# Will this change to a Trainium2 kernel pass its check?

The kernel runs 3 model parts in a row (bertb, ebf, cerebras) on the 8 cores of one Trainium2 chip. It is written with Tile and Bass and kept as a source tree under src/, which a build step joins into one file. The check builds it, runs it in the instruction-level simulator with the race detector on, and compares the outputs with a reference. The source before the change passes.

## The change

~~~diff
--- a/src/bertb/attend.py
+++ b/src/bertb/attend.py
@@ -19,7 +19,7 @@
         nc.tensor.wait_ge(att["mx"], j - 1)
     for b in range(2):
         key = 640 * half + 320 * b
-        op = nc.tensor.matmul(banks[:, b, 0:320], k.t[f"q{head}"][0:64, q : q + m], k.t[f"k{head}"][0:64, key : key + 320], start=True, stop=True)
+        op = nc.tensor.matmul(banks[:, b, 0:320], k.t[f"q{head}"][:, q : q + m], k.t[f"k{head}"][:, key : key + 320], start=True, stop=True)
     op.then_inc(att["sc"], 1)
     nc.vector.wait_ge(att["sc"], j + 1)
     nc.vector.tensor_reduce(k.t["pm"][0:m, j % 8 : j % 8 + 1], banks[:, :, 0:320], AX.XY, ALU.max).then_inc(att["mx"], 1)
@@ -109,7 +109,8 @@
     nc, s = k.nc, k.s
     nc.tensor.wait_ge(s.act, n.act)
     nc.tensor.wait_ge(s.dve, n.dve)
-    nc.tensor.wait_ge(s.pool, n.pool)
+    nc.tensor.wait_ge(s.pool, 12)
+    nc.scalar.preload_act_table_set("natural_log_exp_and_others")
     nc.scalar.wait_ge(s.pe, n.pe)
     nc.vector.wait_ge(s.pe, n.pe)
     nc.vector.memset(k.t["mixa"][:, T:], 0.0)
@@ -140,6 +141,7 @@
 def windows_of_a(k, n):
     nc, s, t = k.nc, k.s, k.t
     nc.gpsimd.wait_ge(s.att["mv"], 3)
+    nc.gpsimd.wait_ge(s.pool, n.pool)
     send = t["send"][0:64]
     nc.gpsimd.tensor_copy(send[:, :, 0:64], t["mixa"][:, 0:SEG0].rearrange("p (r q) -> p r q", r=8)).then_inc(s.pool, 1)
     segs = windows(t["mixa"], SEG0 - 4, 40).rearrange("p (g r) q -> p g r q", g=3)
--- a/src/bertb/ffn.py
+++ b/src/bertb/ffn.py
@@ -12,6 +12,7 @@
     nc, s, t = k.nc, k.s, k.t
     wo = [k.u[f"bertb_wo{h}"] for h in range(2)]
     nc.tensor.wait_ge(s.first["own"], 64)
+    nc.tensor.wait_ge(s.first["rows0"], 32)
     nc.tensor.wait_ge(s.att["mx"], 2 * 16)
     for i in ORDER:
         m = TILES[i][1]
--- a/src/bertb/load.py
+++ b/src/bertb/load.py
@@ -1,23 +1,23 @@
 from concourse import bass
 from src.bertb.config import D, SEG0, SEGS, WIN
 from src.bertb.plan import B_DOWN, B_O
-from src.common import vec
-def rows_act(k):
+def first_act(k):
     nc, s, rows = k.nc, k.s, k.t["rows0"]
+    for i, name in enumerate(("bertb_w_q", "bertb_w_k", "bertb_w_v")):
+        nc.scalar.dma_start(out=k.t["wraw"][:, i], in_=k.ins[name][:, :].rearrange("(k p) n -> p k n", p=128)).then_inc(s.first["wqkv"], 16)
     for i, name in enumerate(("bertb_b_q", "bertb_b_k", "bertb_b_v")):
         nc.scalar.dma_start(out=rows[0:1, 192 * i : 192 * i + 192], in_=bass.AP(k.ins[name], 0, [[192, 1], [1, 192]])).then_inc(s.first["row"], 16)
-    for col, name in ((B_O, "bertb_b_o"), (B_DOWN, "bertb_b_down")):
-        nc.scalar.dma_start(out=rows[0:1, col : col + D], in_=bass.AP(k.ins[name], 0, [[D, 1], [1, D]])).then_inc(s.first["row"], 16)
-    vec.load(nc, s, k.ins, k.t["vec_rows"])
-    for i, name in enumerate(("bertb_g_m", "bertb_b_m")):
-        nc.scalar.dma_start(out=k.t["gm_bm"][:, i, :], in_=bass.AP(k.ins[name], 0, [[0, 120], [1, D]])).then_inc(s.first["bcast"], 16)
 def first_sync(k):
-    nc, s, x = k.nc, k.s, k.ins["bertb_x"]
-    for i, name in enumerate(("bertb_w_q", "bertb_w_k", "bertb_w_v")):
-        nc.sync.dma_start(out=k.t["wraw"][:, i], in_=k.ins[name][:, :].rearrange("(k p) n -> p k n", p=128)).then_inc(s.first["wqkv"], 16)
-    tiles = x[:, :].rearrange("(t p) d -> p t d", p=128)
+    nc, s = k.nc, k.s
+    tiles = k.ins["bertb_x"][:, :].rearrange("(t p) d -> p t d", p=128)
     for i in range(5):
         nc.sync.dma_start(out=k.t["xs"][:, 2 * i : 2 * i + 2, :], in_=tiles[:, 2 * i : 2 * i + 2, :]).then_inc(s.first[f"x{i}"], 16)
+def rows_sync(k):
+    nc, s = k.nc, k.s
+    for col, name in ((B_O, "bertb_b_o"), (B_DOWN, "bertb_b_down")):
+        nc.sync.dma_start(out=k.t["rows0"][0:1, col : col + D], in_=bass.AP(k.ins[name], 0, [[D, 1], [1, D]])).then_inc(s.first["rows0"], 16)
+    for i, name in enumerate(("bertb_g_m", "bertb_b_m")):
+        nc.sync.dma_start(out=k.t["gm_bm"][:, i, :], in_=bass.AP(k.ins[name], 0, [[0, 120], [1, D]])).then_inc(s.first["bcast"], 16)
 def own_sync(k, pid):
     nc, s, x, own, pad = k.nc, k.s, k.ins["bertb_x"], k.t["own"], k.dram["xpad"]
     last = SEG0 + 256 * (SEGS - 1) - 4
--- a/src/bertb/output.py
+++ b/src/bertb/output.py
@@ -8,7 +8,4 @@
         for g in range(3):
             row = 512 + 256 * g + 32 * rank
             to_rank0(out[row : row + 32, :], y0[40 * g + 4 : 40 * g + 36, 1, :], "out0")
-        if rank == 0:
-            k.nc.gpsimd.wait_ge(k.s.rx["out0"], SENDS * sum(exchange.engines(r) for r in range(8)))
-        k.nc.gpsimd.wait_ge(k.s.tx, exchange.ARRIVED + SENDS * exchange.engines(rank))
 
--- a/src/bertb/plan.py
+++ b/src/bertb/plan.py
@@ -10,11 +10,11 @@
         ("xT", [128, 6, PAD], BF16, 15360),
         ("wraw", [128, 3, 6, 192], BF16, 30816),
         ("wab", [128, 3, 6, 128], BF16, 37728),
-        ("ka", [65, T], BF16, 42336),
-        ("kb", [65, T], BF16, 44896),
-        ("qa", [65, T], BF16, 47456),
+        ("ka", [128, T], BF16, 42336),
+        ("kb", [128, T], BF16, 44896),
+        ("qa", [128, T], BF16, 47456),
         ("qbn", [64, PAD], BF16, 50016),
-        ("qb", [65, 8 * HALF], BF16, 52608),
+        ("qb", [128, 8 * HALF], BF16, 52608),
         ("vab", [128, 10, 2, 128], BF16, 54080),
         ("recv", [128, 8, LOC], BF16, 59200),
         ("rows0", [1, 2496], BF16, 62144),
--- a/src/bertb/project.py
+++ b/src/bertb/project.py
@@ -3,27 +3,35 @@
 from src.bertb.plan import AB, RAW
 from src.common.types import ACT, ALU
 CHUNKS = ((0, 512), (512, 512), (1024, 256))
-SELECT = 16
+SELECT = 12
+def frames(k, n):
+    nc, s, t = k.nc, k.s, k.t
+    nc.gpsimd.wait_ge(s.pool, n.pool)
+    for name in ("qa", "ka", "kb", "qb"):
+        nc.gpsimd.memset(t[name][64:128, :], 0.0).then_inc(s.pool, 1)
+    nc.gpsimd.wait_ge(s.pool, n.pool + 4)
+    for head in range(2):
+        nc.gpsimd.memset(t["vab"][:, :, head, HEAD:], 1.0).then_inc(s.pool, 1)
+    nc.gpsimd.wait_ge(s.pool, n.pool + 6)
+    for name in ("ka", "kb"):
+        nc.gpsimd.memset(t[name][64:65, :], 1.0).then_inc(s.pool, 1)
+    return n._replace(pool=n.pool + 8)
 def select(k, n):
     nc, s, t = k.nc, k.s, k.t
     h, not_h = 0, 1
-    nc.vector.memset(t["ka"][64:65, :], 1.0).then_inc(s.dve, 1)
-    nc.vector.memset(t["kb"][64:65, :], 1.0).then_inc(s.dve, 1)
-    for head in range(2):
-        nc.vector.memset(t["vab"][:, :, head, HEAD:], 1.0).then_inc(s.dve, 1)
     raw = t["rows0"][0:1, RAW:AB].rearrange("p (i c) -> p i c", i=3)
     ab = t["rows0"][0:1, AB : AB + 384].rearrange("p (i c) -> p i c", i=3)
     par = t["par"]
     pairs = [(t["wab"][:, i], t["wraw"][:, i], 128) for i in range(3)] + [(ab, raw, 1)]
     nc.vector.wait_ge(s.dve, n.dve)
     nc.vector.wait_ge(s.first["wqkv"], 48)
-    nc.vector.wait_ge(s.first["row"], 80)
+    nc.vector.wait_ge(s.first["row"], 48)
     for out, src, p in pairs:
         nc.vector.tensor_scalar(out[:, :, 0:64], src[:, :, 0:64], par[0:p, not_h : not_h + 1], None, ALU.mult).then_inc(s.dve, 1)
     for out, src, p in pairs:
         nc.vector.tensor_copy(out[:, :, 64:128], src[:, :, 64:128]).then_inc(s.dve, 1)
     for i, (out, src, p) in enumerate(pairs):
-        nc.vector.wait_ge(s.dve, n.dve + 5 + i)
+        nc.vector.wait_ge(s.dve, n.dve + 1 + i)
         nc.vector.scalar_tensor_tensor(out[:, :, 0:64], src[:, :, 128:192], par[0:p, h : h + 1], out[:, :, 0:64], ALU.mult, ALU.add).then_inc(s.dve, 1)
     return n._replace(dve=n.dve + SELECT)
 def transposes(k, n, lo, hi):
@@ -47,7 +55,7 @@
 def groups_before(i):
     return i + 3 * (i // 4)
 def evacs(i):
-    return i // 2 + 1 + 3 * (i // 4)
+    return i // 2 + 1 + 3 * (i // 4) + (SELECT if i % 2 == 0 and i >= 4 else 0)
 def chunk(k, n, c):
     nc, s, t = k.nc, k.s, k.t
     lo, size = CHUNKS[c]
@@ -57,14 +65,14 @@
         g = 3 * c + j
         bank = 4 + g % 4
         pe = n.pe + done + g + 1
-        before = n._replace(act=n.act + done // 2 + g, dve=n.dve + done // 2 + g)
+        before = n._replace(act=n.act + done // 2 + g, dve=n.dve + SELECT + done // 2 + g)
         if j == 0:
             nc.tensor.wait_ge(s.act, before.act)
             nc.tensor.wait_ge(s.dve, before.dve)
         elif g >= 4:
             was = n.act + min(4 * ((g - 4) // 3) + 4, 10) // 2 + g - 3
             nc.tensor.wait_ge(s.act, was)
-            nc.tensor.wait_ge(s.dve, was - n.act + n.dve)
+            nc.tensor.wait_ge(s.dve, was - n.act + n.dve + SELECT)
         if j < 2:
             w = 1 - j
             ps = k.arena.bank(bank, 128, size)
@@ -94,11 +102,12 @@
             nc.scalar.copy(out[64:128], v[64:128]).then_inc(s.act, 1)
 def emit(k, n):
     k.nc.tensor.wait_ge(k.s.pool, 4)
-    k.nc.tensor.wait_ge(k.s.dve, n.dve)
     for c in range(3):
         transposes(k, n, 4 * c, min(4 * c + 4, 10))
+        if c == 0:
+            select(k, n._replace(dve=n.dve + 2))
         chunk(k, n, c)
-    return n._replace(pe=n.pe + 19, act=n.act + 14, dve=n.dve + 14)
+    return n._replace(pe=n.pe + 19, act=n.act + 14, dve=n.dve + 14 + SELECT)
 def half_of_b(k, n):
     nc, s, par = k.nc, k.s, k.t["par"]
     nc.vector.memset(k.t["qbn"][:, T:], 0.0).then_inc(s.dve, 1)
--- a/src/cerebras/output.py
+++ b/src/cerebras/output.py
@@ -1,13 +1,10 @@
 from src.cerebras.config import COLS
 from src.common import exchange
 SENDS = 2
-def send(k, n, sent):
+def send(k, n):
     k.nc.gpsimd.wait_ge(k.s.dve, n.dve)
     k.nc.gpsimd.wait_ge(k.s.act, n.act)
     for rank, to_rank0 in exchange.arms(k):
         for i in range(2):
             to_rank0(k.dram["y2"][128 * i : 128 * i + 128, COLS * rank : COLS * rank + COLS], k.t["y2"][:, i, :], "out2")
-        if rank == 0:
-            k.nc.gpsimd.wait_ge(k.s.rx["out2"], SENDS * sum(exchange.engines(r) for r in range(8)))
-        k.nc.gpsimd.wait_ge(k.s.tx, sent(rank) + SENDS * exchange.engines(rank))
 
--- a/src/cerebras/plan.py
+++ b/src/cerebras/plan.py
@@ -24,7 +24,7 @@
             ("qb_raw", [128, T], BF16, 12448),
             ("qb2", [128, 128], BF16, 12960),
             ("vc", [128, 2, T], BF16, 13216),
-            ("mask", [128, 3, T], BF16, 74048),
+            ("mask", [128, 3, T], BF16, 28320),
             ("prob2", [128, 3, T], BF16, 14240),
             ("prob2T", [128, 3, 2, 128], BF16, 15776),
             ("mix_own", [128, 384], BF16, 17312),
--- a/src/common/consts.py
+++ b/src/common/consts.py
@@ -17,8 +17,9 @@
             ("stat", [128, 32], F32, 3968),
         ],
     )
+def load_id(nc, s, t):
+    nc.sync.dma_start(out=t["pid"][:], in_=bass.AP(nc.partition_id_tensor, 0, [[0, 128], [1, 1]])).then_inc(s.first["pid"], 16)
 def emit(nc, s, n, t):
-    nc.sync.dma_start(out=t["pid"][:], in_=bass.AP(nc.partition_id_tensor, 0, [[0, 128], [1, 1]])).then_inc(s.first["pid"], 16)
     nc.vector.memset(t["vec_rows"][:], 0.0).then_inc(s.dve, 1)
     nc.vector.memset(t["ones"][:], 1.0).then_inc(s.dve, 1)
     nc.vector.memset(t["par"][:, 4:5], -0.5).then_inc(s.dve, 1)
--- a/src/common/exchange.py
+++ b/src/common/exchange.py
@@ -13,9 +13,17 @@
         mask = groups.get_dma_mask_from_physical(arm.pa.phys, phys)
         def send(out, in_, sem):
             k.nc.gpsimd.remote_dma(
-                out_ap=out, in_ap=in_, remote_sem=k.s.rx[sem], local_sem=k.s.tx, pid=to.pnc, routing_id=to.rid, dma_engine_mask=mask
+                out_ap=out, in_ap=in_, remote_sem=k.s.rx[sem], local_sem=k.s.sent, pid=to.pnc, routing_id=to.rid, dma_engine_mask=mask
             )
         yield rank, send
+def finish(k, broadcasts, sends):
+    for arm in k.nc.gpsimd.switch_core_id(n=128):
+        rank = arm.logical % N_CORE
+        if rank == 0:
+            for sem, count in sends:
+                k.nc.gpsimd.wait_ge(k.s.rx[sem], count * sum(engines(r) for r in range(N_CORE)))
+        k.nc.gpsimd.wait_ge(k.s.sent, engines(rank) * sum(count for _, count in sends))
+    k.nc.gpsimd.wait_ge(k.s.tx, ARRIVED * broadcasts)
 def engines(rank):
     return 16 if rank < 4 else 8
 
--- a/src/common/sems.py
+++ b/src/common/sems.py
@@ -10,9 +10,10 @@
     att: dict
     rx: dict
     tx: object
+    sent: object
 ATT = ("sc", "mx", "nm", "rw", "rc", "st", "ex", "av", "mv")
 RX = ("mix0", "key0", "key1", "val0", "val1", "hand", "mix2", "row2", "stat2", "sum2", "out0", "out1", "out2", "seg2")
-FIRST = ("pid", "wqkv", "x0", "x1", "x2", "x3", "x4", "vec", "row", "xpad", "own", "bcast", "pbpad", "row1", "row2", "vec2", "xs2", "ebf_bias0", "ebf_bias1")
+FIRST = ("pid", "wqkv", "x0", "x1", "x2", "x3", "x4", "vec", "row", "rows0", "xpad", "own", "bcast", "pbpad", "row1", "row2", "vec2", "xs2", "ebf_bias0", "ebf_bias1")
 def alloc(tc):
     new = tc.alloc_semaphore
     return Sems(
@@ -25,5 +26,6 @@
         att={k: new(f"att_{k}") for k in ATT},
         rx={k: new(f"rx_{k}") for k in RX},
         tx=new("tx"),
+        sent=new("sent"),
     )
 
--- a/src/common/vec.py
+++ b/src/common/vec.py
@@ -16,11 +16,11 @@
         c += n
     raise KeyError(name)
 def load(nc, s, ins, rows):
-    nc.scalar.wait_ge(s.dve, 1)
+    nc.sync.wait_ge(s.dve, 1)
     for name, n in COLUMNS:
         if name and name not in BY_CORE:
             c = column(name)
-            nc.scalar.dma_start(out=rows[c % 128 : c % 128 + n, c // 128, :], in_=bass.AP(ins[name], 0, [[128, n], [1, 128]])).then_inc(
+            nc.sync.dma_start(out=rows[c % 128 : c % 128 + n, c // 128, :], in_=bass.AP(ins[name], 0, [[128, n], [1, 128]])).then_inc(
                 s.first["vec"], 16
             )
 def transpose(nc, s, n, arena, rows, ident, vec, bank):
--- a/src/ebf/gate.py
+++ b/src/ebf/gate.py
@@ -4,13 +4,13 @@
 from src.common.vec import column
 from src.ebf.config import CH, EPS, LOC
 ORDER = tuple(range(12, 24)) + tuple(range(12))
-SUM_AT, SQ_AT = 18, 24
+SUM_AT = 18
 def up(k, n):
     nc, s, t = k.nc, k.s, k.t
     bias = cols(t["vec"], column("ebf_b_in"), 24)
     for i, h in enumerate(ORDER):
         if i == SUM_AT:
-            sum_channels(k, n, t["uT"], 4, n.act + 12)
+            sum_channels(k, n)
             center(k, n)
         w = k.u[f"ebf_in{h // 6}"]
         if h % 6 == 0:
@@ -25,15 +25,12 @@
         nc.scalar.wait_ge(s.pe, n.pe + i + 1 + (i >= SUM_AT))
         dst = t["uT"][:, h - 12, :] if h >= 12 else t["aT"][:, h, :]
         nc.scalar.activation(out=dst, in_=ps, func=ACT.Gelu_apprx_tanh, bias=bias[h]).then_inc(s.act, 1)
-    nc.tensor.wait_ge(s.dve, n.dve + 3)
-    sum_channels(k, n, t["sq"], 5, 0)
     scale(k, n)
-    return n._replace(pe=n.pe + 26, act=n.act + 24, dve=n.dve + 19, pool=n.pool + 1)
-def sum_channels(k, n, x, bank, act):
-    if act:
-        k.nc.tensor.wait_ge(k.s.act, act)
+    return n._replace(pe=n.pe + 27, act=n.act + 24, dve=n.dve + 20, pool=n.pool + 1)
+def sum_channels(k, n):
+    k.nc.tensor.wait_ge(k.s.act, n.act + 12)
     ones = k.t["ones"][:, 0:128]
-    accumulate(k.nc, k.arena.bank(bank, 128, LOC), [(ones, x[:, c, :]) for c in range(12)]).then_inc(k.s.pe, 1)
+    accumulate(k.nc, k.arena.bank(4, 128, LOC), [(ones, k.t["uT"][:, c, :]) for c in range(12)]).then_inc(k.s.pe, 1)
 def everywhere(stat):
     return stat.unsqueeze(1).broadcast_to([128, 12, LOC])
 def center(k, n):
@@ -46,17 +43,25 @@
     nc.vector.tensor_tensor(t["sq"][:], t["cT"][:], t["cT"][:], ALU.mult).then_inc(s.dve, 1)
 def scale(k, n):
     nc, s, t = k.nc, k.s, k.t
+    nc.tensor.wait_ge(s.dve, n.dve + 3)
+    var = k.arena.bank(5, LOC, 1)
+    accumulate(nc, var, [(t["sq"][:, c, :], t["ones"][:, 0:1]) for c in range(12)]).then_inc(s.pe, 1)
     nc.vector.wait_ge(s.pe, n.pe + 26)
-    nc.vector.tensor_scalar(t["mean_g"][:], k.arena.bank(5, 128, LOC), 1.0 / CH, EPS, ALU.mult, ALU.add).then_inc(s.dve, 1)
+    nc.vector.tensor_scalar(t["var_g"][:, 0:1], var, 1.0 / CH, EPS, ALU.mult, ALU.add).then_inc(s.dve, 1)
     nc.gpsimd.wait_ge(s.dve, n.dve + 4)
-    nc.gpsimd.tensor_tensor(t["rstd_g"][:], t["mean_g"][:], t["par"][:, 4:5].broadcast_to([128, LOC]), ALU.pow).then_inc(s.pool, 1)
+    nc.gpsimd.tensor_tensor(t["var_g"][:, 1:2], t["var_g"][:, 0:1], t["par"][0:LOC, 4:5], ALU.pow).then_inc(s.pool, 1)
     nc.vector.wait_ge(s.pool, n.pool + 1)
-    nc.vector.tensor_tensor(t["cT"][:], t["cT"][:], everywhere(t["rstd_g"][:]), ALU.mult).then_inc(s.dve, 1)
+    nc.vector.tensor_scalar(t["diag_g"][:], t["ident"][0:LOC, 0:LOC], t["var_g"][:, 1:2], None, ALU.mult).then_inc(s.dve, 1)
+    nc.tensor.wait_ge(s.dve, n.dve + 5)
+    rstd = k.arena.bank(4, 128, LOC)
+    accumulate(nc, rstd, [(t["ones_f"][0:LOC, :], t["diag_g"][:])]).then_inc(s.pe, 1)
+    nc.vector.wait_ge(s.pe, n.pe + 27)
+    nc.vector.tensor_tensor(t["cT"][:], t["cT"][:], everywhere(rstd), ALU.mult).then_inc(s.dve, 1)
     gain, bias = cols(t["vec"], column("ebf_g_s"), 12), cols(t["vec"], column("ebf_b_s"), 12)
-    nc.vector.wait_ge(s.dve, n.dve + 5)
+    nc.vector.wait_ge(s.dve, n.dve + 6)
     for c in range(12):
         nc.vector.tensor_scalar(t["uT"][:, c, :], t["cT"][:, c, :], gain[c], bias[c], ALU.mult, ALU.add).then_inc(s.dve, 1)
-    nc.vector.wait_ge(s.dve, n.dve + 17)
+    nc.vector.wait_ge(s.dve, n.dve + 18)
     for side, edge in ((2, slice(0, 4)), (3, slice(LOC - 4, LOC))):
         nc.vector.tensor_scalar(t["uT"][:, :, edge], t["uT"][:, :, edge], t["par"][:, side : side + 1], None, ALU.mult).then_inc(s.dve, 1)
 
--- a/src/ebf/hand.py
+++ b/src/ebf/hand.py
@@ -4,6 +4,7 @@
 def emit(k, n):
     nc, s, t = k.nc, k.s, k.t
     m, x = 32, t["y1"][0:32, :]
+    nc.gpsimd.wait_ge(s.tx, 80)
     nc.gpsimd.wait_ge(s.dve, n.dve)
     nc.gpsimd.wait_ge(s.act, n.act)
     exchange.gather(k, k.dram["y1_all"][:, :], x, "seg2", "R p f -> S (R p) f")
--- a/src/ebf/output.py
+++ b/src/ebf/output.py
@@ -1,13 +1,10 @@
 from src.common import exchange
 SENDS = 3
-def send(k, n, sent):
+def send(k, n):
     k.nc.gpsimd.wait_ge(k.s.dve, n.dve)
     k.nc.gpsimd.wait_ge(k.s.act, n.act)
     for rank, to_rank0 in exchange.arms(k):
         for g in range(3):
             row = 256 * g + 32 * rank
             to_rank0(k.dram["y1"][row : row + 32, :], k.t["y1"][32 * g : 32 * g + 32, :], "out1")
-        if rank == 0:
-            k.nc.gpsimd.wait_ge(k.s.rx["out1"], SENDS * sum(exchange.engines(r) for r in range(8)))
-        k.nc.gpsimd.wait_ge(k.s.tx, sent(rank) + SENDS * exchange.engines(rank))
 
--- a/src/ebf/plan.py
+++ b/src/ebf/plan.py
@@ -9,7 +9,7 @@
 PE_VALUES = PE_KEYS + 6
 PE_QUERIES = PE_VALUES + 2
 PE_GATE = PE_QUERIES + 6
-PE_CONV = PE_GATE + 26
+PE_CONV = PE_GATE + 27
 PE_GATE_OUT = PE_CONV + 3
 PE_ATTEND = PE_GATE_OUT + 6
 PE_PROJECT = PE_ATTEND + 2
@@ -34,10 +34,12 @@
             ("cT", [128, 12, LOC], BF16, 15392),
             ("sq", [128, 12, LOC], BF16, 18272),
             ("mean_g", [128, LOC], F32, 21152),
-            ("rstd_g", [128, LOC], F32, 21632),
+            ("var_g", [LOC, 2], F32, 21632),
+            ("diag_g", [LOC, LOC], F32, 27840),
             ("gated", [128, 12, MID], BF16, 22112),
             ("pairT", [128, 12, MID], BF16, 24576),
-            ("mT", [128, 12, OWN], BF16, 27040),
+            ("mT", [128, 12, OWN], BF16, 15392),
+            ("ones_f", [128, 128], F32, 27328),
             ("prob", [128, 2, D], BF16, 29344),
             ("probT", [128, 2, 6, 128], BF16, 32416),
             ("key_all", [128, 8, 6, OWN], BF16, 35648),
@@ -48,15 +50,15 @@
             ("key_own", [128, 6, OWN], BF16, 58496),
             ("value_own", [OWN, D], BF16, 59648),
             ("qT", [128, 6, LOC], BF16, 61184),
-            ("x2", [OWN, D], BF16, 62624),
-            ("xhat2", [OWN, D], BF16, 64160),
-            ("h2T", [128, 6, OWN], BF16, 65696),
-            ("hid1T", [128, 12, OWN], BF16, 66848),
-            ("y1", [OWN, D], BF16, 69152),
-            ("hand_all", [128, 8, 6, 32], BF16, 70688),
-            ("max_sum", [LOC, 24], F32, 73760),
-            ("sel", [LOC, OWN], BF16, 73856),
-            ("ha_own", [128, 6, OWN], BF16, 66848),
+            ("x2", [OWN, D], BF16, 62720),
+            ("xhat2", [OWN, D], BF16, 64256),
+            ("h2T", [128, 6, OWN], BF16, 65792),
+            ("hid1T", [128, 12, OWN], BF16, 66944),
+            ("y1", [OWN, D], BF16, 61184),
+            ("hand_all", [128, 8, 6, 32], BF16, 69248),
+            ("max_sum", [LOC, 24], F32, 27232),
+            ("sel", [LOC, OWN], BF16, 27040),
+            ("ha_own", [128, 6, OWN], BF16, 66944),
             ("xhat3", [32, D], BF16, 54080),
             ("hand_own", [128, 6, 32], BF16, 58496),
         ],
--- a/src/ebf/project.py
+++ b/src/ebf/project.py
@@ -43,6 +43,7 @@
     return n._replace(pe=n.pe + 2, dve=n.dve + 2, act=n.act + 1)
 def send(k, n):
     nc, s, t = k.nc, k.s, k.t
+    nc.gpsimd.wait_ge(s.tx, 16)
     for i in range(2):
         nc.gpsimd.wait_ge(s.dve, n.dve - 3 + i)
         nc.gpsimd.wait_ge(s.act, n.act - 3 + 2 * i)
--- a/src/ebf/taps.py
+++ b/src/ebf/taps.py
@@ -3,6 +3,7 @@
 from src.ebf.config import LOC, own
 def gate(k, n):
     k.nc.gpsimd.wait_ge(k.s.dve, n.dve)
+    k.nc.gpsimd.wait_ge(k.s.pool, n.pool)
     diagonals(k, "dg7", column("ebf_taps"), 7)
     return n._replace(pool=n.pool + 12)
 def merge(k, n):
@@ -12,8 +13,9 @@
     diagonals(k, "dg3", column("ebf_merge_taps"), 3)
     return n._replace(pool=n.pool + 13)
 def select(k, n):
+    k.nc.gpsimd.memset(k.t["ones_f"][:], 1.0).then_inc(k.s.pool, 1)
     k.nc.gpsimd.tensor_copy(k.t["sel"][:].rearrange("p (g q) -> p g q", g=3), own(k.t["ident"][0:LOC, 0:LOC])).then_inc(k.s.pool, 1)
-    return n._replace(pool=n.pool + 1)
+    return n._replace(pool=n.pool + 2)
 def diagonals(k, out, first, taps):
     t, shape = k.t, [128, taps, 128]
     for c in range(12):
--- a/src/schedule.py
+++ b/src/schedule.py
@@ -36,15 +36,17 @@
 def bertb(k, pid):
     nc, s, t = k.nc, k.s, k.t
     n = Counts()
+    consts.load_id(nc, s, t)
+    load.first_act(k)
     load.first_sync(k)
     n = consts.emit(nc, s, n, t)
-    load.rows_act(k)
+    load.rows_sync(k)
     load.own_sync(k, pid)
-    nc.sync.wait_ge(s.dve, 1)
+    vec.load(nc, s, k.ins, t["vec_rows"])
     cer_load.columns(k, pid)
     ebf_load.position_bias(k)
     stream.load(nc, s, [u for u in k.u.values() if u.after <= bertb_plan.PE_OUT])
-    n = project.select(k, n)
+    n = project.frames(k, n)
     n = project.emit(k, n)
     n = project.half_of_b(k, n)
     n = vec.transpose(nc, s, n, k.arena, t["vec_rows"], t["ident"], t["vec"], 0)
@@ -64,14 +66,14 @@
     ffn.up(k, n)
     n = ffn.down(k, before_up)
     n = ffn.norm_m(k, n)
-    output.send(k, n)
+    n = taps.select(k, n)
     return n
 def ebf(k, n, pid):
     n = norm_in.emit(k, n)
-    n = taps.select(k, n)
     n = ebf_project.keys(k, n)
     n = ebf_project.values(k, n)
     ebf_project.send(k, n)
+    output.send(k, n)
     n = ebf_project.queries(k, n)
     n = gate.up(k, n)
     n = conv.taps(k, n)
@@ -86,11 +88,11 @@
     before_up = n
     mlp.up(k, n)
     n = mlp.down(k, before_up)
-    sent = lambda rank: exchange.ARRIVED * 5 + output.SENDS * exchange.engines(rank)
-    ebf_output.send(k, n, sent)
+    n = hand.emit(k, n)
+    ebf_output.send(k, n)
+    return n
+def cerebras(k, n, pid):
     n = cer_load.masks(k, n)
-    return hand.emit(k, n)
-def cerebras(k, n, pid):
     cer_load.residual(k, pid)
     n = cer_project.gains(k, n)
     n = cer_project.emit(k, n)
@@ -100,8 +102,8 @@
     n = cer_mlp.up(k, n)
     n = cer_mlp.down(k, n)
     n = cer_mlp.total(k, n)
-    sent = lambda rank: exchange.ARRIVED * 11 + (output.SENDS + ebf_output.SENDS) * exchange.engines(rank)
-    cer_output.send(k, n, sent)
+    cer_output.send(k, n)
+    exchange.finish(k, 11, (("out0", output.SENDS), ("out1", ebf_output.SENDS), ("out2", cer_output.SENDS)))
 def store(tc, outs, dram):
     nc = tc.nc
     with tc.If(nc.partition_id() == 0):
~~~

## Review

The change moves loads between queues and moves tile offsets in src/ebf/plan.py and src/cerebras/plan.py. In src/bertb/project.py select moves behind the first transposes. How do the waits and counts in src/bertb/project.py run before the change?

~~~text
$ cat -n src/bertb/project.py | sed -n '1,80p'
1	from concourse import bass
2	from src.bertb.config import HEAD, SEG0, T
3	from src.bertb.plan import AB, RAW
4	from src.common.types import ACT, ALU
5	CHUNKS = ((0, 512), (512, 512), (1024, 256))
6	SELECT = 16
7	def select(k, n):
8	    nc, s, t = k.nc, k.s, k.t
9	    h, not_h = 0, 1
10	    nc.vector.memset(t["ka"][64:65, :], 1.0).then_inc(s.dve, 1)
11	    nc.vector.memset(t["kb"][64:65, :], 1.0).then_inc(s.dve, 1)
12	    for head in range(2):
13	        nc.vector.memset(t["vab"][:, :, head, HEAD:], 1.0).then_inc(s.dve, 1)
14	    raw = t["rows0"][0:1, RAW:AB].rearrange("p (i c) -> p i c", i=3)
15	    ab = t["rows0"][0:1, AB : AB + 384].rearrange("p (i c) -> p i c", i=3)
16	    par = t["par"]
17	    pairs = [(t["wab"][:, i], t["wraw"][:, i], 128) for i in range(3)] + [(ab, raw, 1)]
18	    nc.vector.wait_ge(s.dve, n.dve)
19	    nc.vector.wait_ge(s.first["wqkv"], 48)
20	    nc.vector.wait_ge(s.first["row"], 80)
21	    for out, src, p in pairs:
22	        nc.vector.tensor_scalar(out[:, :, 0:64], src[:, :, 0:64], par[0:p, not_h : not_h + 1], None, ALU.mult).then_inc(s.dve, 1)
23	    for out, src, p in pairs:
24	        nc.vector.tensor_copy(out[:, :, 64:128], src[:, :, 64:128]).then_inc(s.dve, 1)
25	    for i, (out, src, p) in enumerate(pairs):
26	        nc.vector.wait_ge(s.dve, n.dve + 5 + i)
27	        nc.vector.scalar_tensor_tensor(out[:, :, 0:64], src[:, :, 128:192], par[0:p, h : h + 1], out[:, :, 0:64], ALU.mult, ALU.add).then_inc(s.dve, 1)
28	    return n._replace(dve=n.dve + SELECT)
29	def transposes(k, n, lo, hi):
30	    nc, s, t = k.nc, k.s, k.t
31	    for i in range(lo, hi):
32	        bank = i % 4
33	        nc.tensor.wait_ge(s.first[f"x{i // 2}"], 16)
34	        if i >= 4:
35	            nc.tensor.wait_ge(s.act if i % 2 else s.dve, (n.act if i % 2 else n.dve) + evacs(i - 4))
36	        for c in range(6):
37	            op = nc.tensor.transpose(k.arena.bank16(bank, 128, 128, 128 * c), t["xs"][:, i, 128 * c : 128 * c + 128], t["ident"][:])
38	        op.then_inc(s.pe, 1)
39	        src = k.arena.bank16(bank, 128, 768).rearrange("p (c q) -> p c q", c=6)
40	        dst = t["xT"][:, :, 128 * i : 128 * i + 128]
41	        if i % 2:
42	            nc.scalar.wait_ge(s.pe, n.pe + groups_before(i) + 1)
43	            nc.scalar.copy(dst, src).then_inc(s.act, 1)
44	        else:
45	            nc.vector.wait_ge(s.pe, n.pe + groups_before(i) + 1)
46	            nc.vector.tensor_copy(dst, src).then_inc(s.dve, 1)
47	def groups_before(i):
48	    return i + 3 * (i // 4)
49	def evacs(i):
50	    return i // 2 + 1 + 3 * (i // 4)
51	def chunk(k, n, c):
52	    nc, s, t = k.nc, k.s, k.t
53	    lo, size = CHUNKS[c]
54	    tiles = size // 128
55	    done = min(4 * c + 4, 10)
56	    for j in range(3):
57	        g = 3 * c + j
58	        bank = 4 + g % 4
59	        pe = n.pe + done + g + 1
60	        before = n._replace(act=n.act + done // 2 + g, dve=n.dve + done // 2 + g)
61	        if j == 0:
62	            nc.tensor.wait_ge(s.act, before.act)
63	            nc.tensor.wait_ge(s.dve, before.dve)
64	        elif g >= 4:
65	            was = n.act + min(4 * ((g - 4) // 3) + 4, 10) // 2 + g - 3
66	            nc.tensor.wait_ge(s.act, was)
67	            nc.tensor.wait_ge(s.dve, was - n.act + n.dve)
68	        if j < 2:
69	            w = 1 - j
70	            ps = k.arena.bank(bank, 128, size)
71	            for c6 in range(6):
72	                nc.tensor.matmul(ps, t["wab"][:, w, c6, :], t["xT"][:, c6, lo : lo + size], start=c6 == 0, stop=False)
73	            nc.tensor.matmul(ps, t["rows0"][0:1, AB + 128 * w : AB + 128 * w + 128], t["ones"][0:1, 0:size], start=False, stop=True).then_inc(s.pe, 1)
74	        else:
75	            for i in range(tiles):
76	                ps = k.arena.bank(bank, 128, 128, 128 * i)
77	                for c6 in range(6):
78	                    nc.tensor.matmul(ps, t["xT"][:, c6, lo + 128 * i : lo + 128 * i + 128], t["wab"][:, 2, c6, :], start=c6 == 0, stop=False)
79	                op = nc.tensor.matmul(ps, t["ones"][0:1, 0:128], t["rows0"][0:1, AB + 256 : AB + 384], start=False, stop=True)
80	            op.then_inc(s.pe, 1)
~~~

Who increments and waits on which semaphore in src/bertb/attend.py, in the part the change does not show?

~~~text
$ cat -n src/bertb/attend.py | sed -n '1,80p'
1	from src.bertb.config import SEG0, T
2	from src.bertb.project import windows
3	from src.common.types import ACT, ALU, AX
4	CHUNKS = (("a", 0, 256), ("a", 256, 512), ("a", 768, 512), ("b", 256, 480), ("b", 0, 256))
5	N_KEY = T // 128
6	N_UNIT = sum(-(-q // 128) for _, _, q in CHUNKS)
7	RING = 4
8	def units(c):
9	    _, q0, nq = CHUNKS[c]
10	    return [(q0 + u, min(128, nq - u)) for u in range(0, nq, 128)]
11	def unit0(c):
12	    return sum(len(units(i)) for i in range(c))
13	def score(k, c, u, half):
14	    nc, att = k.nc, k.s.att
15	    head, (q, m) = CHUNKS[c][0], units(c)[u]
16	    j = 2 * (unit0(c) + u) + half
17	    banks = k.arena.bank(2 * (j % 2), m, 1024).rearrange("p (b x) -> p b x", b=2)
18	    if j >= 2:
19	        nc.tensor.wait_ge(att["mx"], j - 1)
20	    for b in range(2):
21	        key = 640 * half + 320 * b
22	        op = nc.tensor.matmul(banks[:, b, 0:320], k.t[f"q{head}"][0:64, q : q + m], k.t[f"k{head}"][0:64, key : key + 320], start=True, stop=True)
23	    op.then_inc(att["sc"], 1)
24	    nc.vector.wait_ge(att["sc"], j + 1)
25	    nc.vector.tensor_reduce(k.t["pm"][0:m, j % 8 : j % 8 + 1], banks[:, :, 0:320], AX.XY, ALU.max).then_inc(att["mx"], 1)
26	def negate(k, c, u):
27	    nc, att = k.nc, k.s.att
28	    m, g = units(c)[u][1], unit0(c) + u
29	    nc.vector.wait_ge(att["mx"], 2 * g + 2)
30	    if g >= 4:
31	        nc.vector.wait_ge(att["rw"], g - 3)
32	    nc.vector.tensor_reduce(k.t["nm"][0:m, g % 4 : g % 4 + 1], k.t["pm"][0:m, 2 * g % 8 : 2 * g % 8 + 2], AX.X, ALU.max, negate=True).then_inc(att["nm"], 1)
33	def turn(k, c, u):
34	    nc, att = k.nc, k.s.att
35	    m, g = units(c)[u][1], unit0(c) + u
36	    nc.tensor.wait_ge(att["nm"], g + 1)
37	    if u == 0:
38	        nc.tensor.wait_ge(att["rc"], c)
39	    row = k.arena.bank(6, 1, m, 128 * u, row0=64)
40	    nc.tensor.matmul(row, k.t["nm"][0:m, g % 4 : g % 4 + 1], k.t["ident"][0:m, 0:m], start=True, stop=True).then_inc(att["rw"], 1)
41	def row_copy(k, c):
42	    head, q0, nq = CHUNKS[c]
43	    k.nc.scalar.wait_ge(k.s.att["rw"], unit0(c + 1))
44	    k.nc.scalar.copy(k.t[f"q{head}"][64:65, q0 : q0 + nq], k.arena.bank(6, 1, nq, row0=64)).then_inc(k.s.att["rc"], 1)
45	def turned(k, c, i):
46	    nc, att = k.nc, k.s.att
47	    head, q0, nq = CHUNKS[c]
48	    e = N_KEY * c + i
49	    if i == 0:
50	        nc.tensor.wait_ge(att["rc"], c + 1)
51	    if e >= 2:
52	        nc.tensor.wait_ge(att["ex"], e - 1)
53	    nc.tensor.matmul(
54	        k.arena.bank(4 + e % 2, 128, nq), k.t[f"k{head}"][:, 128 * i : 128 * i + 128], k.t[f"q{head}"][:, q0 : q0 + nq], start=True, stop=True
55	    ).then_inc(att["st"], 1)
56	def exponential(k, c, i):
57	    nc, att = k.nc, k.s.att
58	    nq, e = CHUNKS[c][2], N_KEY * c + i
59	    nc.scalar.wait_ge(att["st"], e + 1)
60	    if e >= RING:
61	        nc.scalar.wait_ge(att["av"], e - RING + 1)
62	    nc.scalar.activation(out=k.t["pt"][:, e % RING, 0:nq], in_=k.arena.bank(4 + e % 2, 128, nq), func=ACT.Exp).then_inc(att["ex"], 1)
63	def product(k, c, i):
64	    nc, att = k.nc, k.s.att
65	    head, _, nq = CHUNKS[c]
66	    e = N_KEY * c + i
67	    nc.tensor.wait_ge(att["ex"], e + 1)
68	    if i == 0:
69	        nc.tensor.wait_ge(att["mv"], c)
70	    nc.tensor.matmul(
71	        k.arena.bank(7, 128, nq), k.t["vab"][:, i, "ab".index(head), :], k.t["pt"][:, e % RING, 0:nq], start=i == 0, stop=i == N_KEY - 1
72	    ).then_inc(att["av"], 1)
73	def inverse(k, n, c):
74	    nc, s, att, t = k.nc, k.s, k.s.att, k.t
75	    nq = CHUNKS[c][2]
76	    nc.scalar.wait_ge(att["av"], N_KEY * (c + 1))
77	    if c:
78	        nc.scalar.wait_ge(att["mv"], c)
79	    nc.scalar.activation(out=t["rinv"][:, 0:nq], in_=k.arena.bank(7, 64, nq, row0=64), func=ACT.Ln).then_inc(s.act, 1)
80	    nc.scalar.wait_ge(s.act, n.act + 2 * c + 1)
~~~

Which waits stand in lines 81 to 147 of src/bertb/attend.py, where the change replaces the pool count by 12 and moves a wait to windows_of_a?

~~~text
$ cat -n src/bertb/attend.py | sed -n '81,147p'
81	    nc.scalar.activation(out=t["rinv"][:, 0:nq], in_=t["rinv"][:, 0:nq], func=ACT.Exp, scale=-1.0).then_inc(s.act, 1)
82	def mix(k, n, c):
83	    nc, s, att, t = k.nc, k.s, k.s.att, k.t
84	    head, q0, nq = CHUNKS[c]
85	    num, rinv = k.arena.bank(7, 64, nq), t["rinv"][:, 0:nq]
86	    nc.vector.wait_ge(s.act, n.act + 2 * c + 2)
87	    if head == "a":
88	        nc.vector.tensor_tensor(t["mixa"][:, q0 : q0 + nq], num, rinv, ALU.mult).then_inc(att["mv"], 1)
89	        return
90	    dve = n.dve + 2 * (c - 3)
91	    for half in range(2):
92	        nc.vector.tensor_scalar(t["kept"][:, half, 0:nq], rinv, t["par"][0:64, 1 - half : 2 - half], None, ALU.mult).then_inc(s.dve, 1)
93	    for half in range(2):
94	        nc.vector.wait_ge(s.dve, dve + 1 + half)
95	        out = t["send"][64:128]
96	        if q0 == 0:
97	            out, by = out[:, :, 32 * half : 32 * half + 32], lambda ap: ap.rearrange("p (r q) -> p r q", r=8)
98	        else:
99	            out = out[:, :, 64:].rearrange("p r (g q) -> p g r q", g=3)[:, :, :, 20 * half : 20 * half + 20]
100	            by = lambda ap: ap.rearrange("p (g r q) -> p g r q", g=3, r=8)
101	        op = nc.vector.tensor_tensor(out, by(num), by(t["kept"][:, half, 0:nq]), ALU.mult)
102	    op.then_inc(att["mv"], 1)
103	def items(c):
104	    out = [(score, c, u, half) for u in range(len(units(c))) for half in range(2)]
105	    for u in range(len(units(c))):
106	        out.insert(min(len(out), 2 * u + 4 + u), (turn, c, u))
107	    return out
108	def emit(k, n):
109	    nc, s = k.nc, k.s
110	    nc.tensor.wait_ge(s.act, n.act)
111	    nc.tensor.wait_ge(s.dve, n.dve)
112	    nc.tensor.wait_ge(s.pool, n.pool)
113	    nc.scalar.wait_ge(s.pe, n.pe)
114	    nc.vector.wait_ge(s.pe, n.pe)
115	    nc.vector.memset(k.t["mixa"][:, T:], 0.0)
116	    def run(item):
117	        f, c, u = item[0], item[1], item[2]
118	        f(k, *item[1:])
119	        if f is score and item[3] == 1:
120	            negate(k, c, u)
121	    for item in items(0):
122	        run(item)
123	    row_copy(k, 0)
124	    for c in range(len(CHUNKS)):
125	        ahead = items(c + 1) if c + 1 < len(CHUNKS) else []
126	        turned(k, c, 0)
127	        turned(k, c, 1)
128	        for i in range(N_KEY):
129	            exponential(k, c, i)
130	            for item in ahead[len(ahead) * i // 9 : len(ahead) * (i + 1) // 9] if i < 9 else []:
131	                run(item)
132	            product(k, c, i)
133	            if i + 2 < N_KEY:
134	                turned(k, c, i + 2)
135	            if i == N_KEY - 2 and ahead:
136	                row_copy(k, c + 1)
137	        inverse(k, n, c)
138	        mix(k, n, c)
139	    return n._replace(act=n.act + 2 * len(CHUNKS), dve=n.dve + 4)
140	def windows_of_a(k, n):
141	    nc, s, t = k.nc, k.s, k.t
142	    nc.gpsimd.wait_ge(s.att["mv"], 3)
143	    send = t["send"][0:64]
144	    nc.gpsimd.tensor_copy(send[:, :, 0:64], t["mixa"][:, 0:SEG0].rearrange("p (r q) -> p r q", r=8)).then_inc(s.pool, 1)
145	    segs = windows(t["mixa"], SEG0 - 4, 40).rearrange("p (g r) q -> p g r q", g=3)
146	    nc.gpsimd.tensor_copy(send[:, :, 64:].rearrange("p r (g q) -> p g r q", g=3), segs).then_inc(s.pool, 1)
147	    return n._replace(pool=n.pool + 2)
~~~

The lines showed score before row_copy in item order, both in src/bertb/attend.py. Which counts do the vector engine and the pool engine raise in src/common/consts.py, on which the new constant 12 rests?

~~~text
$ cat -n src/common/consts.py | sed -n '1,42p'
1	from concourse import bass
2	from src.common import arena as A
3	from src.common.types import ALU, BF16, F32, U32
4	def tensors(arena):
5	    return A.table(
6	        arena, A.CONST, A.DIAG,
7	        [
8	            ("ident", [128, 128], BF16, 0),
9	            ("flip", [128, 120], BF16, 256),
10	            ("ones", [128, 512], BF16, 512),
11	            ("vec", [128, 384], F32, 1536),
12	            ("vec_rows", [128, 3, 128], BF16, 3072),
13	            ("par", [128, 8], F32, 3840),
14	            ("pid", [128, 1], U32, 3872),
15	            ("pid_f", [128, 1], F32, 3904),
16	            ("bit", [128, 1], U32, 3936),
17	            ("stat", [128, 32], F32, 3968),
18	        ],
19	    )
20	def emit(nc, s, n, t):
21	    nc.sync.dma_start(out=t["pid"][:], in_=bass.AP(nc.partition_id_tensor, 0, [[0, 128], [1, 1]])).then_inc(s.first["pid"], 16)
22	    nc.vector.memset(t["vec_rows"][:], 0.0).then_inc(s.dve, 1)
23	    nc.vector.memset(t["ones"][:], 1.0).then_inc(s.dve, 1)
24	    nc.vector.memset(t["par"][:, 4:5], -0.5).then_inc(s.dve, 1)
25	    nc.gpsimd.memset(t["ident"][:], 0.0).then_inc(s.pool, 1)
26	    nc.gpsimd.memset(t["flip"][:], 0.0).then_inc(s.pool, 1)
27	    nc.gpsimd.wait_ge(s.pool, n.pool + 2)
28	    for name, base, step, width in (("ident", 0, -1, 128), ("flip", -119, 1, 120)):
29	        nc.gpsimd.affine_select(
30	            out=t[name][:], in_=t[name][:], compare_op=ALU.not_equal, fill=1.0, base=base, pattern=[[step, width]], channel_multiplier=1
31	        ).then_inc(s.pool, 1)
32	    par, pid_f = t["par"], t["pid_f"]
33	    nc.vector.wait_ge(s.first["pid"], 16)
34	    nc.vector.tensor_copy(pid_f[:], t["pid"][:]).then_inc(s.dve, 1)
35	    nc.vector.tensor_scalar(t["bit"][:], t["pid"][:], 1, None, ALU.bitwise_and).then_inc(s.dve, 1)
36	    nc.vector.wait_ge(s.dve, n.dve + 5)
37	    nc.vector.tensor_scalar(par[:, 2:3], pid_f[:], 0.5, None, ALU.is_gt).then_inc(s.dve, 1)
38	    nc.vector.tensor_scalar(par[:, 3:4], pid_f[:], 6.5, None, ALU.is_lt).then_inc(s.dve, 1)
39	    nc.vector.tensor_copy(par[:, 0:1], t["bit"][:]).then_inc(s.dve, 1)
40	    nc.vector.wait_ge(s.dve, n.dve + 8)
41	    nc.vector.tensor_scalar(par[:, 1:2], par[:, 0:1], -1.0, 1.0, ALU.mult, ALU.add).then_inc(s.dve, 1)
42	    return n._replace(pool=n.pool + 4, dve=n.dve + 9)
~~~

consts raises pool by 4, so 4 plus 8 of frames gives 12. Hazards: y0 and y1 now unguarded after their sends, moved ebf tiles, widened q and k tiles. What lies where in src/bertb/plan.py?

~~~text
$ cat -n src/bertb/plan.py | sed -n '1,58p'
1	from concourse import bass
2	from src.bertb.config import D, HALF, LOC, T
3	from src.common import arena as A
4	from src.common.stream import Unit, by_chunks
5	from src.common.types import BF16, F32
6	PAD = T + 8
7	def tensors(arena):
8	    first = [
9	        ("xs", [128, 10, D], BF16, 0),
10	        ("xT", [128, 6, PAD], BF16, 15360),
11	        ("wraw", [128, 3, 6, 192], BF16, 30816),
12	        ("wab", [128, 3, 6, 128], BF16, 37728),
13	        ("ka", [65, T], BF16, 42336),
14	        ("kb", [65, T], BF16, 44896),
15	        ("qa", [65, T], BF16, 47456),
16	        ("qbn", [64, PAD], BF16, 50016),
17	        ("qb", [65, 8 * HALF], BF16, 52608),
18	        ("vab", [128, 10, 2, 128], BF16, 54080),
19	        ("recv", [128, 8, LOC], BF16, 59200),
20	        ("rows0", [1, 2496], BF16, 62144),
21	        ("own", [120, 2, D], BF16, 67136),
22	        ("gm_bm", [120, 2, D], BF16, 70208),
23	        ("pm", [128, 8], F32, 73280),
24	        ("nm", [128, 16], BF16, 73312),
25	        ("y0", [120, 2, D], BF16, 73568),
26	    ]
27	    over_xs = [
28	        ("pt", [128, 4, 512], BF16, 0),
29	        ("mixa", [64, PAD], BF16, 4096),
30	        ("send", [128, 8, LOC], BF16, 6688),
31	        ("rinv", [64, 512], F32, 9632),
32	        ("kept", [64, 2, 480], F32, 11680),
33	    ]
34	    ffn = [
35	        ("zhat", [120, 2, D], BF16, 15360),
36	        ("x1T", [128, 6, LOC], BF16, 18432),
37	        ("hidT", [128, 24, LOC], BF16, 20640),
38	        ("tmp", [120, 2, D], F32, 29472),
39	    ]
40	    return A.table(arena, A.WORK, A.END, first + over_xs + ffn)
41	PE_PROJECT, PE_VEC, PE_OUT, PE_NORM, PE_UP, PE_DOWN, PE_END = 0, 19, 22, 24, 28, 52, 57
42	ATT = {"sc": 32, "mx": 32, "nm": 16, "rw": 16, "rc": 5, "st": 50, "ex": 50, "av": 50, "mv": 5}
43	RAW, AB, B_O, B_DOWN = 0, 576, 960, 1728
44	def units(ins):
45	    wo, up, down = ins["bertb_w_o"], ins["bertb_w_up"], ins["bertb_w_down"]
46	    lo, hi = slice(0, 64), slice(64, 128)
47	    out = []
48	    for h in range(2):
49	        a = bass.AP(wo, 128 * h * D, [[D, 64], [192 * D, 4], [1, D]])
50	        b = bass.AP(wo, 64 * D, [[D, 64], [192 * D, 4], [1, D]])
51	        out.append(Unit(f"bertb_wo{h}", [128, 4, D], [(lo, a), (hi, b)], PE_NORM))
52	    for b in range(4):
53	        src = up[:, 768 * b : 768 * b + 768].rearrange("(k p) n -> p k n", p=128)
54	        out.append(Unit(f"bertb_up{b}", [128, 6, 768], by_chunks(src, 3), PE_UP + 6 * b + 6))
55	    for b in range(4):
56	        src = down[768 * b : 768 * b + 768, :].rearrange("(k p) n -> p k n", p=128)
57	        out.append(Unit(f"bertb_down{b}", [128, 6, D], by_chunks(src, 3), PE_DOWN + b + 1 + b // 3))
58	    return out
~~~

The old mask offset 74048 of src/cerebras/plan.py moves to 28320, and y1 at 61184 must stay whole until its send ends. Which cerebras tiles lie over these bytes?

~~~text
$ cat -n src/cerebras/plan.py | sed -n '1,60p'
1	from concourse import bass
2	from src.common import arena as A
3	from src.common.stream import Unit, by_chunks
4	from src.common.types import BF16, F32
5	from src.cerebras.config import COLS, D, HID, T
6	from src.ebf import plan as before
7	PE_PROJECT = before.PE_END
8	PE_ATTEND = PE_PROJECT + 6
9	PE_OUT = PE_ATTEND + 9
10	PE_NORM = PE_OUT + 2
11	PE_UP = PE_NORM + 4
12	PE_DOWN = PE_UP + 6
13	PE_SUM = PE_DOWN + 8
14	PE_END = PE_SUM + 1
15	B_V, B_O, B_DOWN = 0, 256, 448
16	def tensors(arena):
17	    return A.table(
18	        arena, A.WORK, A.END,
19	        [
20	            ("hT", [128, 12, T], BF16, 0),
21	            ("rows2", [1, 640], BF16, 9632),
22	            ("kc", [128, 2, T], BF16, 10912),
23	            ("qa2", [128, T], BF16, 11936),
24	            ("qb_raw", [128, T], BF16, 12448),
25	            ("qb2", [128, 128], BF16, 12960),
26	            ("vc", [128, 2, T], BF16, 13216),
27	            ("mask", [128, 3, T], BF16, 74048),
28	            ("prob2", [128, 3, T], BF16, 14240),
29	            ("prob2T", [128, 3, 2, 128], BF16, 15776),
30	            ("mix_own", [128, 384], BF16, 17312),
31	            ("xs2", [128, 2, COLS], BF16, 18080),
32	            ("row_own", [128, 2, COLS], BF16, 18848),
33	            ("stat_own", [128, 2, 6], F32, 19616),
34	            ("soft", [128, 8], F32, 19680),
35	            ("mix_all", [128, 8, 384], BF16, 19712),
36	            ("row_all", [128, 8, 2, COLS], BF16, 25856),
37	            ("stat_all", [128, 8, 2, 6], F32, 32000),
38	            ("xhat4", [128, 2, D], BF16, 32416),
39	            ("h4T", [128, 12, T], BF16, 38560),
40	            ("hid4T", [128, 6, T], BF16, 44704),
41	            ("part", [128, 2, D], BF16, 47776),
42	            ("sum_all", [128, 8, 2 * COLS], BF16, 53920),
43	            ("y2", [128, 2, COLS], BF16, 60064),
44	        ],
45	    )
46	def units(ins, pid):
47	    heads = slice(None)
48	    out = []
49	    for i, name in enumerate("kqv"):
50	        w = ins[f"cerebras_w_{name}"]
51	        a = w[:, bass.ds(pid % 2 * 256, 128)].rearrange("(k p) n -> p k n", p=128)
52	        b = w[:, 128:256].rearrange("(k p) n -> p k n", p=128)
53	        out.append(Unit(f"cerebras_{name}", [128, 12, 256], [((heads, heads, slice(0, 128)), a), ((heads, heads, slice(128, 256)), b)], PE_PROJECT + 2 * i + 2))
54	    rows = lambda name: ins[f"cerebras_w_{name}"][:, :].rearrange("(k p) n -> p k n", p=128)
55	    out.append(Unit("cerebras_o", [128, 12, COLS], by_chunks(rows("o"), 6), PE_NORM))
56	    for b in range(2):
57	        out.append(Unit(f"cerebras_up{b}", [128, 6, HID], by_chunks(rows("up")[:, 6 * b : 6 * b + 6], 3), PE_DOWN))
58	    for b in range(2):
59	        out.append(Unit(f"cerebras_down{b}", [128, 6, 768], by_chunks(rows("down")[:, :, 768 * b : 768 * b + 768], 3), PE_DOWN + 4 * b + 4))
60	    return out
~~~

In src/bertb/plan.py hidT spans 20640 to 29472, with LOC 184 from 2208 = 6*184*2, so new sel at 27040 and ones_f at 27328 lie over hidT. Which pool waits stand between the down matmuls and the end of norm_m in src/bertb/ffn.py, lines 89 to 113?

~~~text
$ cat -n src/bertb/ffn.py | sed -n '89,113p'
89	        for i in ORDER:
90	            first, m = TILES[i]
91	            for b in range(2):
92	                op = nc.tensor.matmul(
93	                    pair(k, 4 + 2 * i, m)[:, b], t["hidT"][:, h, first : first + m], w.tensor[:, h % 6, 384 * b : 384 * b + 384], start=False, stop=h == 23
94	                )
95	            if h == 23 or (h % 6 == 5 and i == ORDER[1]):
96	                op.then_inc(s.pe, 1)
97	    return n._replace(pe=n.pe + 29, act=n.act + 24)
98	def norm_m(k, n):
99	    nc, s, t = k.nc, k.s, k.t
100	    nc.vector.wait_ge(s.first["bcast"], 32)
101	    for o, i in enumerate(ORDER):
102	        m = TILES[i][1]
103	        dve, pool = n.dve + 5 * o, n.pool + 2 * o
104	        col = lambda c: t["stat"][0:m, 16 * i + c : 16 * i + c + 1]
105	        ps, tmp = pair(k, 4 + 2 * i, m), t["tmp"][0:m, i, :]
106	        nc.vector.wait_ge(s.pe, n.pe - 1 + o)
107	        norm.stats(nc, s, dve, pool, ps, t["stat"], m, 16 * i, EPS, t["par"], shift=False)
108	        nc.vector.wait_ge(s.dve, dve + 3)
109	        nc.vector.scalar_tensor_tensor(halves(tmp), ps, col(norm.MEAN), halves(t["gm_bm"][0:m, 0, :]), ALU.subtract, ALU.mult).then_inc(s.dve, 1)
110	        nc.vector.wait_ge(s.dve, dve + 4)
111	        nc.vector.wait_ge(s.pool, pool + 2)
112	        nc.vector.scalar_tensor_tensor(t["y0"][0:m, i, :], tmp, col(norm.RSTD), t["gm_bm"][0:m, 1, :], ALU.mult, ALU.add).then_inc(s.dve, 1)
113	    return n._replace(dve=n.dve + 10, pool=n.pool + 4)
~~~

norm_m calls norm.stats. Does src/common/norm.py put work on the pool engine, and behind which waits?

~~~text
$ cat -n src/common/norm.py | sed -n '1,23p'
1	from src.common.types import ACT, ALU
2	MEAN, VAR, RSTD, SHIFT = 12, 13, 14, 15
3	REGION = 16
4	def stats(nc, s, dve, pool, x, stat, m, base, eps, par, shift=True):
5	    st = stat[0:m, base : base + 12].rearrange("p (a b) -> p a b", a=2)
6	    for i in range(2):
7	        nc.vector.bn_stats(out=st[:, i, :], in_=x[:, i, :]).then_inc(s.dve, 1)
8	    nc.vector.wait_ge(s.dve, dve + 2)
9	    nc.vector.bn_aggr(out=stat[0:m, base + MEAN : base + VAR + 1], in_=st).then_inc(s.dve, 1)
10	    rstd(nc, s, dve + 3, pool, stat, m, base, eps, par)
11	    if shift:
12	        col = lambda c: stat[0:m, base + c : base + c + 1]
13	        nc.gpsimd.wait_ge(s.pool, pool + 2)
14	        nc.gpsimd.tensor_scalar(col(SHIFT), col(MEAN), col(RSTD), -1.0, ALU.mult, ALU.mult).then_inc(s.pool, 1)
15	def rstd(nc, s, dve, pool, stat, m, base, eps, par):
16	    col = lambda c: stat[0:m, base + c : base + c + 1]
17	    nc.gpsimd.wait_ge(s.dve, dve)
18	    nc.gpsimd.tensor_scalar(col(VAR), col(VAR), eps, None, ALU.add).then_inc(s.pool, 1)
19	    nc.gpsimd.wait_ge(s.pool, pool + 1)
20	    nc.gpsimd.tensor_tensor(col(RSTD), col(VAR), par[0:m, 4:5], ALU.pow).then_inc(s.pool, 1)
21	def normalize(nc, s, out, x, stat, m, base):
22	    col = lambda c: stat[0:m, base + c : base + c + 1]
23	    nc.scalar.activation(out=out, in_=x, func=ACT.Identity, bias=col(SHIFT), scale=col(RSTD)).then_inc(s.act, 1)
~~~

taps.select stands behind norm_m's pool wait on the last down statistics, so hidT is closed. How does src/ebf/hand.py use y1, key_own bytes, hand_all and the pool queue, now that it stands ahead of the send of y1 and of the masks?

~~~text
$ cat -n src/ebf/hand.py | sed -n '1,23p'
1	from src.common import exchange, norm
2	from src.common.mm import halves
3	from src.ebf.config import EPS
4	def emit(k, n):
5	    nc, s, t = k.nc, k.s, k.t
6	    m, x = 32, t["y1"][0:32, :]
7	    nc.gpsimd.wait_ge(s.dve, n.dve)
8	    nc.gpsimd.wait_ge(s.act, n.act)
9	    exchange.gather(k, k.dram["y1_all"][:, :], x, "seg2", "R p f -> S (R p) f")
10	    nc.vector.wait_ge(s.dve, n.dve)
11	    nc.vector.wait_ge(s.act, n.act)
12	    norm.stats(nc, s, n.dve, n.pool, halves(x), t["stat"], m, 0, EPS, t["par"])
13	    nc.scalar.wait_ge(s.pool, n.pool + 3)
14	    norm.normalize(nc, s, t["xhat3"][:], x, t["stat"], m, 0)
15	    nc.tensor.wait_ge(s.act, n.act + 1)
16	    for c in range(6):
17	        op = nc.tensor.transpose(k.arena.bank16(0, 128, m, m * c), t["xhat3"][:, 128 * c : 128 * c + 128], t["ident"][0:m, 0:m])
18	    op.then_inc(s.pe, 1)
19	    nc.vector.wait_ge(s.pe, n.pe + 1)
20	    nc.vector.tensor_copy(t["hand_own"][:].rearrange("p c q -> p (c q)"), k.arena.bank16(0, 128, 6 * m)).then_inc(s.dve, 1)
21	    nc.gpsimd.wait_ge(s.dve, n.dve + 4)
22	    exchange.gather(k, t["hand_all"][:].rearrange("p r c q -> p r (c q)"), t["hand_own"][:].rearrange("p c q -> p (c q)"), "hand", "R p f -> S p R f")
23	    return n._replace(dve=n.dve + 4, pool=n.pool + 3, act=n.act + 1, pe=n.pe + 1)
~~~

hand writes no y1; row_all's writer is unread. Which lines over src/ touch mT, sel, max_sum, mask, mix_all, row_all or hand_all?

~~~text
$ grep -rnE '"(mT|sel|max_sum|mask|mix_all|row_all|mix2|row2|stat2|hand_all|x2|y2)"\]?[^,]?[^,]' src
src/ebf/hand.py:22:    exchange.gather(k, t["hand_all"][:].rearrange("p r c q -> p r (c q)"), t["hand_own"][:].rearrange("p c q -> p (c q)"), "hand", "R p f -> S p R f")
src/ebf/mlp.py:14:    nc.scalar.copy(halves(t["x2"][:]), x).then_inc(s.act, 1)
src/ebf/mlp.py:45:        accumulate(nc, ps, [(t["ident"][0:OWN, 0:OWN], t["x2"][:, part])], stop=False)
src/ebf/merge.py:48:        accumulate(nc, ps, [(t["sel"][:], t["y0"][0:LOC, 1, part])], stop=False)
src/ebf/merge.py:55:        out = t["mT"][:, 4 * g : 4 * g + 4, :].rearrange("p c q -> p (c q)")
src/ebf/merge.py:69:            op = accumulate(nc, pair(k.arena, 4, OWN)[:, b], [(t["mT"][:, c, :], w[:, 384 * b : 384 * b + 384])], start=False, stop=c == 11)
src/ebf/taps.py:15:    k.nc.gpsimd.tensor_copy(k.t["sel"][:].rearrange("p (g q) -> p g q", g=3), own(k.t["ident"][0:LOC, 0:LOC])).then_inc(k.s.pool, 1)
src/ebf/attend.py:28:    nc.vector.tensor_reduce(t["max_sum"][:, h : h + 1], ps, AX.X, ALU.max, negate=True).then_inc(att["nm"], 1)
src/ebf/attend.py:35:        out=t["prob"][0:LOC, h % 2, :], in_=k.arena.bank(2 * (h % 2), LOC, 768), func=ACT.Exp, bias=t["max_sum"][:, h : h + 1],
src/ebf/attend.py:36:        accum_out=t["max_sum"][:, 12 + h : 13 + h],
src/ebf/attend.py:75:    sums = t["max_sum"][:, 12:24]
src/schedule.py:26:        shapes = {"y0": [1280, 768], "y1": [768, 768], "y2": [256, 1536], "y1_all": [256, 768], "xpad": [264, 768], "pbpad": [12, ebf_plan.PB]}
src/schedule.py:110:        nc.sync.dma_start(out=outs[2][:, :], in_=dram["y2"][:, :])
src/cerebras/output.py:9:            to_rank0(k.dram["y2"][128 * i : 128 * i + 128, COLS * rank : COLS * rank + COLS], k.t["y2"][:, i, :], "out2")
src/cerebras/mlp.py:11:    nc.vector.wait_ge(s.rx["stat2"], 16)
src/cerebras/mlp.py:16:    nc.vector.wait_ge(s.rx["row2"], 16)
src/cerebras/mlp.py:21:        nc.vector.tensor_scalar(rows, t["row_all"][:, :, i, :], col(norm.MEAN), col(norm.RSTD), ALU.subtract, ALU.mult).then_inc(s.dve, 1)
src/cerebras/mlp.py:87:    out = t["y2"][:].rearrange("p i c -> p (i c)")
src/cerebras/project.py:13:        src = t["hand_all"][:, :, c % 6, :]
src/cerebras/project.py:46:    nc.tensor.wait_ge(s.first["row2"], 64)
src/cerebras/attend.py:13:        accumulate(nc, k.arena.bank(u, 128, T), [(t["ident"][:], t["mask"][:, u, :]), (q, t["kc"][:, a, :])]).then_inc(s.pe, 1)
src/cerebras/attend.py:37:    exchange.gather(k, t["mix_all"][:], t["mix_own"][:], "mix2", "R p f -> S p R f")
src/cerebras/load.py:15:        nc.sync.dma_start(out=t[0:1, B_V + 128 * i : B_V + 128 * i + 128], in_=ins["cerebras_b_v"][bass.ds(first, 128)].unsqueeze(0)).then_inc(k.s.first["row2"], 16)
src/cerebras/load.py:17:        nc.sync.dma_start(out=t[0:1, col : col + COLS], in_=ins[name][:].unsqueeze(0)).then_inc(k.s.first["row2"], 16)
src/cerebras/load.py:19:    nc, s, mask, par = k.nc, k.s, k.t["mask"], k.t["par"]
src/cerebras/out.py:13:    nc.tensor.wait_ge(s.rx["mix2"], 16)
src/cerebras/out.py:15:        heads = [(t["mix_all"][:, r, 128 * i : 128 * i + 128], w.tensor[:, head_a(r), :]) for r in range(8)]
src/cerebras/out.py:16:        heads += [(t["mix_all"][:, 2 * j + i, 256:384], w.tensor[:, 3 * j + 1, :]) for j in range(4)]
src/cerebras/out.py:26:    exchange.gather(k, t["row_all"][:].rearrange("p r i c -> p r (i c)"), t["row_own"][:].rearrange("p i c -> p (i c)"), "row2", "R p f -> S p R f")
~~~

The grep put the mix2 wait of src/cerebras/out.py line 13 before row2 on line 26. In src/cerebras/attend.py, do the reads of mask end before the mix2 gather on line 37, so that a remote row_all write cannot reach mask at 28320 to 29856 early?

~~~text
$ cat -n src/cerebras/attend.py | sed -n '1,38p'
1	from src.cerebras.config import T
2	from src.common import exchange
3	from src.common.mm import accumulate
4	from src.common.types import ACT, ALU, AX
5	TILES = ((0, 0), (0, 1), (1, 0))
6	def emit(k, n):
7	    nc, s, t = k.nc, k.s, k.t
8	    soft = lambda c: t["soft"][:, c : c + 1]
9	    nc.tensor.wait_ge(s.dve, n.dve)
10	    nc.tensor.wait_ge(s.act, n.act)
11	    for u, (a, i) in enumerate(TILES):
12	        q = (t["qa2"], t["qb2"])[a][:, 128 * i : 128 * i + 128]
13	        accumulate(nc, k.arena.bank(u, 128, T), [(t["ident"][:], t["mask"][:, u, :]), (q, t["kc"][:, a, :])]).then_inc(s.pe, 1)
14	        nc.vector.wait_ge(s.pe, n.pe + u + 1)
15	        nc.vector.tensor_reduce(soft(u), k.arena.bank(u, 128, T), AX.X, ALU.max, negate=True).then_inc(s.dve, 1)
16	        nc.scalar.wait_ge(s.dve, n.dve + u + 1)
17	        nc.scalar.activation(out=t["prob2"][:, u, :], in_=k.arena.bank(u, 128, T), func=ACT.Exp, bias=soft(u), accum_out=soft(3 + u)).then_inc(s.act, 1)
18	    for u in range(3):
19	        nc.vector.wait_ge(s.act, n.act + u + 1)
20	        nc.vector.reciprocal(soft(3 + u), soft(3 + u)).then_inc(s.dve, 1)
21	        nc.vector.wait_ge(s.dve, n.dve + 4 + 2 * u)
22	        nc.vector.tensor_scalar(t["prob2"][:, u, :], t["prob2"][:, u, :], soft(3 + u), None, ALU.mult).then_inc(s.dve, 1)
23	        nc.tensor.wait_ge(s.dve, n.dve + 5 + 2 * u)
24	        for i in range(2):
25	            op = nc.tensor.transpose(k.arena.bank16(5 + u, 128, 128, 128 * i), t["prob2"][:, u, 128 * i : 128 * i + 128], t["ident"][:])
26	        op.then_inc(s.pe, 1)
27	    for u, (a, _) in enumerate(TILES):
28	        nc.vector.wait_ge(s.pe, n.pe + 4 + u)
29	        nc.vector.tensor_copy(t["prob2T"][:, u].rearrange("p i q -> p (i q)"), k.arena.bank16(5 + u, 128, T)).then_inc(s.dve, 1)
30	        nc.tensor.wait_ge(s.dve, n.dve + 10 + u)
31	        values = lambda i: t["vc"][:, i, 128 * a : 128 * a + 128]
32	        accumulate(nc, k.arena.bank(u, 128, 128), [(values(i), t["prob2T"][:, u, i, :]) for i in range(2)]).then_inc(s.pe, 1)
33	    for u in range(3):
34	        nc.vector.wait_ge(s.pe, n.pe + 7 + u)
35	        nc.vector.tensor_copy(t["mix_own"][:, 128 * u : 128 * u + 128], k.arena.bank(u, 128, 128)).then_inc(s.dve, 1)
36	    nc.gpsimd.wait_ge(s.dve, n.dve + 15)
37	    exchange.gather(k, t["mix_all"][:], t["mix_own"][:], "mix2", "R p f -> S p R f")
38	    return n._replace(pe=n.pe + 9, dve=n.dve + 15, act=n.act + 3)
~~~

Mask reads (line 13) precede mix2 (line 37), and out waits for mix2 before row2. The split of tx into tx and sent could strand a wait that counted both. Where is tx waited on?

~~~text
$ grep -rnE '\.tx\b|rstd_g|SQ_AT|"cT"|\["(row|bcast|pid)"\]|wait_ge\(.*pool, [0-9]|dtype|F32\b.*bank|def bank' src
src/ebf/output.py:12:        k.nc.gpsimd.wait_ge(k.s.tx, sent(rank) + SENDS * exchange.engines(rank))
src/ebf/gate.py:7:SUM_AT, SQ_AT = 18, 24
src/ebf/gate.py:44:    nc.vector.tensor_tensor(t["cT"][:], t["uT"][:], everywhere(t["mean_g"][:]), ALU.subtract).then_inc(s.dve, 1)
src/ebf/gate.py:46:    nc.vector.tensor_tensor(t["sq"][:], t["cT"][:], t["cT"][:], ALU.mult).then_inc(s.dve, 1)
src/ebf/gate.py:52:    nc.gpsimd.tensor_tensor(t["rstd_g"][:], t["mean_g"][:], t["par"][:, 4:5].broadcast_to([128, LOC]), ALU.pow).then_inc(s.pool, 1)
src/ebf/gate.py:54:    nc.vector.tensor_tensor(t["cT"][:], t["cT"][:], everywhere(t["rstd_g"][:]), ALU.mult).then_inc(s.dve, 1)
src/ebf/gate.py:58:        nc.vector.tensor_scalar(t["uT"][:, c, :], t["cT"][:, c, :], gain[c], bias[c], ALU.mult, ALU.add).then_inc(s.dve, 1)
src/ebf/plan.py:34:            ("cT", [128, 12, LOC], BF16, 15392),
src/ebf/plan.py:37:            ("rstd_g", [128, LOC], F32, 21632),
src/common/arena.py:18:    def place(self, name, shape, dtype, offset):
src/common/arena.py:20:        return self.nc.alloc_sbuf_tensor_at(name, shape, dtype, offset=offset)
src/common/arena.py:21:    def bank(self, b, rows, cols, lo=0, row0=0):
src/common/arena.py:23:    def bank16(self, b, rows, cols, lo=0):
src/common/arena.py:27:    for name, shape, dtype, offset in rows:
src/common/arena.py:28:        size = 4 if dtype == F32 else 2
src/common/arena.py:32:        out[name] = arena.place(name, shape, dtype, base + offset)
src/common/consts.py:21:    nc.sync.dma_start(out=t["pid"][:], in_=bass.AP(nc.partition_id_tensor, 0, [[0, 128], [1, 1]])).then_inc(s.first["pid"], 16)
src/common/consts.py:33:    nc.vector.wait_ge(s.first["pid"], 16)
src/common/consts.py:34:    nc.vector.tensor_copy(pid_f[:], t["pid"][:]).then_inc(s.dve, 1)
src/common/consts.py:35:    nc.vector.tensor_scalar(t["bit"][:], t["pid"][:], 1, None, ALU.bitwise_and).then_inc(s.dve, 1)
src/common/exchange.py:5:    k.nc.gpsimd.remote_dma_broadcast_einops(out, in_, remote_sem=k.s.rx[sem], local_sem=k.s.tx, rearrange=pattern)
src/common/exchange.py:7:    k.nc.gpsimd.remote_dma_broadcast_einops(out, in_, remote_sem=k.s.rx[sem], local_sem=k.s.tx, repeat=pattern, sizes=sizes or None)
src/common/exchange.py:16:                out_ap=out, in_ap=in_, remote_sem=k.s.rx[sem], local_sem=k.s.tx, pid=to.pnc, routing_id=to.rid, dma_engine_mask=mask
src/cerebras/output.py:12:        k.nc.gpsimd.wait_ge(k.s.tx, sent(rank) + SENDS * exchange.engines(rank))
src/bertb/output.py:13:        k.nc.gpsimd.wait_ge(k.s.tx, exchange.ARRIVED + SENDS * exchange.engines(rank))
src/bertb/project.py:20:    nc.vector.wait_ge(s.first["row"], 80)
src/bertb/project.py:96:    k.nc.tensor.wait_ge(k.s.pool, 4)
src/bertb/ffn.py:100:    nc.vector.wait_ge(s.first["bcast"], 32)
src/bertb/load.py:8:        nc.scalar.dma_start(out=rows[0:1, 192 * i : 192 * i + 192], in_=bass.AP(k.ins[name], 0, [[192, 1], [1, 192]])).then_inc(s.first["row"], 16)
src/bertb/load.py:10:        nc.scalar.dma_start(out=rows[0:1, col : col + D], in_=bass.AP(k.ins[name], 0, [[D, 1], [1, D]])).then_inc(s.first["row"], 16)
src/bertb/load.py:13:        nc.scalar.dma_start(out=k.t["gm_bm"][:, i, :], in_=bass.AP(k.ins[name], 0, [[0, 120], [1, D]])).then_inc(s.first["bcast"], 16)
~~~

The pattern for tx matched waits in the three output files and no others, which the change removes.

## Verdict

1. src/bertb/attend.py score now contracts 128 rows. frames raises pool from 4 to 12 and PE waits for 12; row 64 of q stays zero until row_copy, which waits for turns queued behind the scores. Closed.
2. select gives 12 vector steps after two evacuations; evacs(4) is 2+1+3+12=18, equal to 2+12+3+1. Closed.
3. sel and ones_f lie over hidT (20640-29472). In the pool queue norm_m's rstd stands ahead and waits for statistics taken after the last down matmul. Closed.
4. y0 (73568) and y1 (61184-62720) lose the wait after their sends. mask, max_sum and sel leave y0's bytes, hand_all ends at 72320, and y2 starts at 60064, 768 bytes. Closed.
5. mask (28320-29856) lies inside row_all. Cores read mask before mix2, and out waits for mix2 before row2. Closed.
6. tx serves broadcasts alone: 16 after mix0, 80 after five; hand's wait for 80 precedes the overwrite of key_own. Closed.
7. Open, judged small: the float32 matmul, the table preload and the count of 11 broadcasts were not traced through the libraries or all files. The weightiest risk, tile reuse, comes out ordered.

Forecast: passes.

## The check

~~~text
tile_stack_bertb_ebf_cerebras.py: 41 modules, 1861 lines
Relative error of output 0 in the simulator: 3.541e-03
Relative error of output 1 in the simulator: 5.658e-03
Relative error of output 2 in the simulator: 6.309e-03
1 passed
~~~

## What the pass rests on

The check passed, with output errors 3.541e-03, 5.658e-03 and 6.309e-03. The choice that most carries the deferred wait seems to be keeping later tiles off y0's bytes from 73568. Which files in lib/concourse hold the race detector and its handling of remote DMA reads?

~~~text
$ grep -rnE 'RaceCondition|race_detect|class .*Race|remote_dma.*(race|clock)' lib/concourse
(library or docs, not printed)
~~~

Over src/ as it now stands, which lines wait on or raise sent and tx, and where does y0 appear?

~~~text
$ grep -rnE '\.sent\b|\.tx\b|"y0"|"mask"|output\.send|SENDS =' src
src/ebf/output.py:2:SENDS = 3
src/ebf/norm_in.py:7:    x = t["y0"][0:LOC, 1, :]
src/ebf/hand.py:7:    nc.gpsimd.wait_ge(s.tx, 80)
src/ebf/project.py:46:    nc.gpsimd.wait_ge(s.tx, 16)
src/ebf/merge.py:48:        accumulate(nc, ps, [(t["sel"][:], t["y0"][0:LOC, 1, part])], stop=False)
src/schedule.py:26:        shapes = {"y0": [1280, 768], "y1": [768, 768], "y2": [256, 1536], "y1_all": [256, 768], "xpad": [264, 768], "pbpad": [12, ebf_plan.PB]}
src/schedule.py:76:    output.send(k, n)
src/schedule.py:92:    ebf_output.send(k, n)
src/schedule.py:105:    cer_output.send(k, n)
src/schedule.py:110:        nc.sync.dma_start(out=outs[0][:, :], in_=dram["y0"][:, :])
src/common/exchange.py:5:    k.nc.gpsimd.remote_dma_broadcast_einops(out, in_, remote_sem=k.s.rx[sem], local_sem=k.s.tx, rearrange=pattern)
src/common/exchange.py:7:    k.nc.gpsimd.remote_dma_broadcast_einops(out, in_, remote_sem=k.s.rx[sem], local_sem=k.s.tx, repeat=pattern, sizes=sizes or None)
src/common/exchange.py:16:                out_ap=out, in_ap=in_, remote_sem=k.s.rx[sem], local_sem=k.s.sent, pid=to.pnc, routing_id=to.rid, dma_engine_mask=mask
src/common/exchange.py:25:        k.nc.gpsimd.wait_ge(k.s.sent, engines(rank) * sum(count for _, count in sends))
src/common/exchange.py:26:    k.nc.gpsimd.wait_ge(k.s.tx, ARRIVED * broadcasts)
src/cerebras/output.py:3:SENDS = 2
src/cerebras/plan.py:27:            ("mask", [128, 3, T], BF16, 28320),
src/cerebras/attend.py:13:        accumulate(nc, k.arena.bank(u, 128, T), [(t["ident"][:], t["mask"][:, u, :]), (q, t["kc"][:, a, :])]).then_inc(s.pe, 1)
src/cerebras/load.py:19:    nc, s, mask, par = k.nc, k.s, k.t["mask"], k.t["par"]
src/bertb/output.py:2:SENDS = 4
src/bertb/output.py:5:    y0, out = k.t["y0"], k.dram["y0"]
src/bertb/plan.py:25:        ("y0", [120, 2, D], BF16, 73568),
src/bertb/ffn.py:113:        nc.vector.scalar_tensor_tensor(t["y0"][0:m, i, :], tmp, col(norm.RSTD), t["gm_bm"][0:m, 1, :], ALU.mult, ALU.add).then_inc(s.dve, 1)
~~~

The lines show out0 read from y0 with its completion counted on sent, awaited at src/common/exchange.py line 25 alone; tx at hand counts other transfers. Nothing orders a write over y0 before then. Does the check fail when mask returns to 74048, inside y0?

The place of mask at 28320 keeps it off y0, which spans 73568 to 76640. The out0 sends read y0 and raise sent, on which only finish waits, after the masks are written. The wait for tx at 80 in hand counts broadcasts issued before out0. With mask back at 74048, the pool memset in src/cerebras/load.py line 20 writes over bytes that the out0 sends read, with no wait on their completion between, so the race detector should report a RaceCondition.

~~~diff
--- a/src/cerebras/plan.py
+++ b/src/cerebras/plan.py
@@ -24,7 +24,7 @@
             ("qb_raw", [128, T], BF16, 12448),
             ("qb2", [128, 128], BF16, 12960),
             ("vc", [128, 2, T], BF16, 13216),
-            ("mask", [128, 3, T], BF16, 28320),
+            ("mask", [128, 3, T], BF16, 74048),
             ("prob2", [128, 3, T], BF16, 14240),
             ("prob2T", [128, 3, 2, 128], BF16, 15776),
             ("mix_own", [128, 384], BF16, 17312),
~~~

Data race: the race detector likely raises RaceCondition between the pool memset of mask and the remote DMA that reads y0 for out0; the build should still succeed.

~~~text
tile_stack_bertb_ebf_cerebras.py: 41 modules, 1861 lines
E   concourse.bass_interp.WorkerRaceCondition: Worker process crashed during simulation: 1 (exit code 1), 2 (exit code 1), 3 (exit code 1), 4 (exit code 1), 5 (exit code 1), 6 (exit code 1), 7 (exit code 1), 8 (exit code 1)
E   Worker 1 raised bass_rust.RaceCondition: Single-core race (core 0)
E   WRITE(timed_kernel/mask_174) without proper synchronization with prior op READ(timed_kernel/y0_120) that updates sent to 16, but this WRITE only waited on sent >= 0. The prior op reads the source of core 0's remote-DMA group 5: 1 of 1 directions arrived; core 0 semaphore 152: arrival value 16, this WRITE is ordered after 0 (semaphore values counted in increments since the start of the program). The prior op is SDMA packets on hostgen queue block 1 (after this core's REBASE #1) engines 0,1,2,3,4,5,6,7,8,9,10,11,12,13,14,15 (#5 on engine 0).
E   Prior Instruction I-2037 :  PL RemoteDMAHostgenTriggerAnt out=[dt.bfloat16@y0_rows_set:[[1, 1], [1, 49152]]] in=[dt.bfloat16@timed_kernel/y0_120_set:[[1536, 64], [1, 768]]] local_sem_update=SyncUpdate(sync_type='semaphore', id=157, ant_name='sent', update_mode='sem-add-imm', update_value=16, update_reg=None) dma_engine_masks=[65535] alu_ops=[0] n_srcs=[1] n_dsts=[1] dst_core_ids=[4] dst_routing_ids=[0] dst_write_sems=[152] dst_write_sem_names=['rx_out0'] src_core_ids=[256] src_read_sems=[256] src_read_sem_names=['']  layer=timed_kernel
E   Current Instruction I-4455 :  PL Memset out=[dt.bfloat16@timed_kernel/mask_174_set:[[768, 128], [1, 512]]] mode=Const constant=0  update:S[pool]++1 layer=timed_kernel
E   Prior READ AP: PhysicalAccessPattern(ap=[[1536, 64], [1, 768]], offset=0, dtype=dt.bfloat16, dynamic_ap_info=None, memref='timed_kernel/y0_120', memsetref='timed_kernel/y0_120_set', shape_register=None, bass_ap=None)
E   Current WRITE AP: PhysicalAccessPattern(ap=[[768, 128], [1, 512]], offset=0, dtype=dt.bfloat16, dynamic_ap_info=None, memref='timed_kernel/mask_174', memsetref='timed_kernel/mask_174_set', shape_register=None, bass_ap=None)
E   Shadow view of prior READ:1056
E   Shadow view of current WRITE:2241
E   Prior Instruction Traceback:
E     File "test_sim_stack_bertb_ebf_cerebras.py", line 1161, in test_tile_stack_bertb_ebf_cerebras
E       _rtest()
E     File "test_sim_stack_bertb_ebf_cerebras.py", line 867, in test_tile_stack_bertb_ebf_cerebras
E       _ret = tile_stack_bertb_ebf_cerebras_kernel(tc, ins, outs)
E     File "src/main.py:15, in tile_stack_bertb_ebf_cerebras_kernel
E       schedule__run(tc, ins, outs)
E     File "src/schedule.py:33, in schedule__run
E       n = schedule__ebf(k, n, pid)
E     File "src/schedule.py:76, in schedule__ebf
E       bertb_output__send(k, n)
E     File "src/bertb/output.py:7, in bertb_output__send
E       to_rank0(out[64 * rank : 64 * rank + 64, :], y0[0:64, 0, :], "out0")
E     File "src/common/exchange.py:15, in send
E       k.nc.gpsimd.remote_dma(
E   Current Instruction Traceback:
E     File "test_sim_stack_bertb_ebf_cerebras.py", line 1161, in test_tile_stack_bertb_ebf_cerebras
E       _rtest()
E     File "test_sim_stack_bertb_ebf_cerebras.py", line 867, in test_tile_stack_bertb_ebf_cerebras
E       _ret = tile_stack_bertb_ebf_cerebras_kernel(tc, ins, outs)
E     File "src/main.py:15, in tile_stack_bertb_ebf_cerebras_kernel
E       schedule__run(tc, ins, outs)
E     File "src/schedule.py:34, in schedule__run
E       schedule__cerebras(k, n, pid)
E     File "src/schedule.py:95, in schedule__cerebras
E       n = cerebras_load__masks(k, n)
E     File "src/cerebras/load.py:20, in cerebras_load__masks
E       nc.gpsimd.memset(mask[:, 0:2, :], 0.0).then_inc(s.pool, 1)
E   caused by RuntimeError: in instruction I-4455: OpDebugInfo(OpDebugInfoData { op_name: None, tensorizer_id: None, filename: Some("tile_stack_bertb_ebf_cerebras.py"), lineno: Some(995), bass_funcname: Some("cerebras_load__masks"), kernel_name: Some("test_tile_stack_bertb_ebf_cerebras:timed_kernel"), 
E   (The other workers' errors are in this exception's `raised`, and on stderr.)
1 failed
~~~

## Why

The change moves the wait for the completed `y0` sends to `finish` in src/common/exchange.py, where the pool engine waits on `sent` after the cerebras output. src/cerebras/plan.py moves `mask` from 74048 to 28320, off `y0`, which starts at 73568 and spans 3072 bytes. The changed kernel passed; with `mask` alone put back at 74048, RaceCondition named the memset in src/cerebras/load.py line 20 against the out0 read of `y0`, with the write ordered after `sent` >= 0. That run isolates the placement of `mask`; it does not isolate the moves of `sel`, `max_sum` and `hand_all`, the `tx` waits or the new counts. In these versions, `mask` over `y0` held with a wait for the sends before its memset, `mask` elsewhere held with that wait deferred, and `mask` over `y0` with the wait deferred failed.

Read before the verdict: src/bertb/project.py:1-80, src/bertb/attend.py:1-80, src/bertb/attend.py:81-147, src/common/consts.py:1-42, src/bertb/plan.py:1-58, src/cerebras/plan.py:1-60, src/bertb/ffn.py:89-113, src/common/norm.py:1-23, src/ebf/hand.py:1-23, src/cerebras/attend.py:1-38.
